# Will this change to a Trainium2 kernel pass its check?

The kernel runs 3 model parts in a row (loftr, citri, dsdec) on the 8 cores of one Trainium2 chip. It is written with Tile and Bass and kept as a source tree under src/, which a build step joins into one file. The check builds it, runs it in the instruction-level simulator with the race detector on, and compares the outputs with a reference. The source before the change passes.

## The change

~~~diff
--- a/src/citri/pair.py
+++ b/src/citri/pair.py
@@ -3,12 +3,12 @@
 HALF = 16
 def norm(k):
     with solo(k, "pair", k.a.h3[:], k.a.h3p[:]):
-        exchange.to_partner(k, ((k.mark.h3, 1),), k.a.h3p[:], k.a.h3[:], k.pair.h3, k.pair.credit)
+        exchange.to_partner(k, ((k.mark.h3, 1),), k.a.h3p[:], k.a.h3[:], k.pair.h3, k.pair.credit, dbg=k.dbg[0])
         k.nc.gpsimd.nop().then_inc(k.mark.pair, 1)
     k.tc.no_sync_barrier()
 def parts(k, n):
     with solo(k, "parts", k.a.psend[:], k.a.precv[:]):
-        exchange.to_partner(k, ((k.pair.credit, HALF), (k.act, n.act)), k.a.precv[:], k.a.psend[:], k.pair.parts)
+        exchange.to_partner(k, ((k.pair.credit, HALF), (k.act, n.act)), k.a.precv[:], k.a.psend[:], k.pair.parts, dbg=k.dbg[1])
         k.nc.gpsimd.nop().then_inc(k.mark.parts, 1)
     k.tc.no_sync_barrier()
 
--- a/src/common/exchange.py
+++ b/src/common/exchange.py
@@ -1,4 +1,4 @@
-from src.common.cores import CHIP_ARMS, engines, target
+from src.common.cores import BY_CORE, CHIP_ARMS, engines, target
 EVERY = [list(range(8))]
 def broadcast(tc, *moves, before=None):
     with tc.collective(replica_groups=EVERY, shared_outs=[dst for dst, _, _ in moves], sems=len(moves)) as cc:
@@ -9,7 +9,7 @@
             cc.wait_inc(recv, inc, acquire=[dst])
         return cc.last_trigger
 GATHER = dict(repeat="R p f -> S p R f")
-def to_partner(k, ready, dst, src, there, credit=None):
+def to_partner(k, ready, dst, src, there, credit=None, dbg=None):
     pool = k.nc.gpsimd
     for arm in pool.switch_core_id(n=CHIP_ARMS):
         other = target(arm, arm.logical % 8 ^ 1)
@@ -19,4 +19,9 @@
         pool.remote_dma(dst, src, remote_sem=there, local_sem=k.sent.pair, **other)
         if credit:
             pool.remote_sem_update(remote_sem=credit, local_sem=k.sent.pair, **other)
+        rank = arm.logical % 8
+        if rank:
+            pool.remote_sem_update(remote_sem=dbg[rank], local_sem=k.dbgs, **target(arm, 0))
+            for i in range(1, 8):
+                pool.nop().then_inc(dbg[i], engines(BY_CORE[i]))
 
--- a/src/common/kernel.py
+++ b/src/common/kernel.py
@@ -21,6 +21,8 @@
         self.small, self.fin, self.mark = sems("small", SMALL), sems("fin", SECTIONS), sems("mark", MARKS)
         self.far, self.sent, self.own = sems("far", ROWS, fresh=True), sems("sent", ROWS + " pair"), sems("own", "y0 y1")
         self.pair = sems("pair", "credit h3 parts", fresh=True)
+        self.dbg = [[tc.alloc_semaphore(f"dbg{j}_{i}", fresh=True) for i in range(8)] for j in range(2)]
+        self.dbgs = tc.alloc_semaphore("dbgs")
         self.y0 = tc.nc.dram_tensor("y0_every", [1280, 512], BF)
         self.y1 = tc.nc.dram_tensor("y1_every", [1024, 1024], BF)
 
--- a/src/dsdec/final.py
+++ b/src/dsdec/final.py
@@ -6,7 +6,7 @@
     return n._replace(pool=n.pool + 1)
 def send(k, n):
     places = [[(k.a.fall[:, r, :], k.a.fs[:])] for r in range(8)]
-    rows.send(k, places, k.far.fs, k.sent.fs, ((k.dve, n.dve),), ((k.sent.y0, 3), (k.sent.y1, 2), (k.sent.fs, 1)))
+    rows.send(k, places, k.far.fs, k.sent.fs, ((k.dve, n.dve),), ((k.sent.y0, 3), (k.sent.y1, 2), (k.sent.fs, 1), (k.dbgs, 2)))
 def total(k, n):
     nc, a = k.nc, k.a
     o = a.fall[:].rearrange("p r (i t) -> p (r i) t", i=2)
--- a/src/schedule.py
+++ b/src/schedule.py
@@ -4,6 +4,7 @@
 from src.citri import out as out2
 from src.citri import plan as plan2
 from src.common import consts, rows, stream
+from src.common.cores import BY_CORE, engines
 from src.common.kernel import START
 from src.common.sections import close, section, solo
 from src.dsdec import cache, context, final, latent, scores, vectors, weights
@@ -82,6 +83,9 @@
     with section(k, "pair", "0123", plan2.PAIR, ("gate", 3, "e2s hid2 wup wgate", "4567")):
         stream.behind(k, 2)
         load3.latent(k)
+        for i in range(1, 8):
+            k.nc.sync.wait_ge(k.dbg[0][i], engines(BY_CORE[i]))
+            k.nc.sync.nop()
         n = vectors.pad(k, n, k.a.wgate)
         n = cache.keys(k, n, 4)
         n = cache.latents(k, n, 5, ((6, 7, 0),))
@@ -100,6 +104,9 @@
     with section(k, "gate", "01234567", plan3.GATE, ("kvs", 1, "kvs"), ("qs", 2, "qs"), ("y1r", 1, "y1r")):
         stream.behind(k, 3)
         stream.run(k, plan3.WUV, load3.third(k))
+        for i in range(1, 8):
+            k.nc.sync.wait_ge(k.dbg[1][i], engines(BY_CORE[i]))
+            k.nc.sync.nop()
         n = down.own(k, n, range(6))
         n = gate.excite(k, n)
         n = w = down.own(k, n, range(6, 8))
~~~

## Review

The diff gives to_partner in src/common/exchange.py a block that increments dbg[rank] on core 0 and then dbg[1] to dbg[7] locally by engines(BY_CORE[i]). This look reads the whole file: what does to_partner wait on, and under which arm does each local increment run?

~~~text
$ cat -n src/common/exchange.py | sed -n '1,40p'
1	from src.common.cores import CHIP_ARMS, engines, target
2	EVERY = [list(range(8))]
3	def broadcast(tc, *moves, before=None):
4	    with tc.collective(replica_groups=EVERY, shared_outs=[dst for dst, _, _ in moves], sems=len(moves)) as cc:
5	        if before:
6	            before()
7	        incs = [cc.remote_dma_broadcast_einops(dst, src, remote_sem=recv, **pattern) for (dst, src, pattern), recv in zip(moves, cc.sems)]
8	        for (dst, _, _), recv, inc in zip(moves, cc.sems, incs):
9	            cc.wait_inc(recv, inc, acquire=[dst])
10	        return cc.last_trigger
11	GATHER = dict(repeat="R p f -> S p R f")
12	def to_partner(k, ready, dst, src, there, credit=None):
13	    pool = k.nc.gpsimd
14	    for arm in pool.switch_core_id(n=CHIP_ARMS):
15	        other = target(arm, arm.logical % 8 ^ 1)
16	        assert engines(arm, arm.logical % 8 ^ 1) == 16
17	        for sem, value in ready:
18	            pool.wait_ge(sem, value)
19	        pool.remote_dma(dst, src, remote_sem=there, local_sem=k.sent.pair, **other)
20	        if credit:
21	            pool.remote_sem_update(remote_sem=credit, local_sem=k.sent.pair, **other)
~~~

Lines 12 to 21 show to_partner waiting on each ready pair before the remote_dma, inside every CHIP_ARMS arm; the new block follows line 21, and its local increments sit under if rank. From the import in line 1 this look opens src/common/cores.py: what do engines, target and CHIP_ARMS return, and what is BY_CORE?

~~~text
$ cat -n src/common/cores.py | sed -n '1,60p'
1	from concourse.libnrt import ArmIdentity
2	from concourse.replica_groups import get_dma_mask_from_physical
3	CHIP_ARMS = 128
4	ARMS = [ArmIdentity(k, n=CHIP_ARMS) for k in range(CHIP_ARMS)]
5	BY_CORE = {arm.logical: arm for arm in ARMS}
6	def target(arm, rank):
7	    pa = BY_CORE[arm.logical - arm.logical % 8 + rank].pa
8	    return dict(pid=pa.pnc, routing_id=pa.rid, dma_engine_mask=get_dma_mask_from_physical(arm.pa.phys, pa.phys))
9	def engines(arm, rank=0):
10	    return bin(target(arm, rank)["dma_engine_mask"]).count("1")
11	def arrivals(count):
12	    (total,) = {sum(engines(BY_CORE[c + r]) for r in range(1, 8)) for c in range(0, CHIP_ARMS, 8)}
13	    return total * count
~~~

src/common/cores.py lines 5 to 10 show engines(arm, 0) counts the bits of the DMA mask towards rank 0, and BY_CORE maps logical number to arm. The final.py hunk adds (k.dbgs, 2) to rows.send: where are rows.send, the sent semaphores and local_sem defined or used in src, and who waits on them?

~~~text
$ grep -rnE 'def send|rows\.send|k\.sent|\.sent\b|local_sem|final\.send' src
src/schedule.py:154:        rows.send(k, out.places(k, k.y0), k.far.y0, k.sent.y0)
src/schedule.py:168:        rows.send(k, out2.places(k, k.y1), k.far.y1, k.sent.y1)
src/schedule.py:198:        final.send(k, d)
src/schedule.py:199:        k.nc.gpsimd.wait_ge(k.sent.pair, 48)
src/common/rows.py:6:def send(k, places, far, sent, ready=(), ends=()):
src/common/rows.py:14:                pool.remote_dma(dst, src, remote_sem=far, local_sem=sent, **target(arm, 0))
src/common/exchange.py:19:        pool.remote_dma(dst, src, remote_sem=there, local_sem=k.sent.pair, **other)
src/common/exchange.py:21:            pool.remote_sem_update(remote_sem=credit, local_sem=k.sent.pair, **other)
src/common/kernel.py:22:        self.far, self.sent, self.own = sems("far", ROWS, fresh=True), sems("sent", ROWS + " pair"), sems("own", "y0 y1")
src/dsdec/final.py:7:def send(k, n):
src/dsdec/final.py:9:    rows.send(k, places, k.far.fs, k.sent.fs, ((k.dve, n.dve),), ((k.sent.y0, 3), (k.sent.y1, 2), (k.sent.fs, 1)))
~~~

The grep places rows.send at src/common/rows.py line 6, with a remote_dma to rank 0 at line 14, and final.send's ends at final.py line 9. This look reads rows.py from its start: on which arms are the ends waited for, and by what multiple of engines does (k.dbgs, 2) count?

~~~text
$ cat -n src/common/rows.py | sed -n '1,30p'
1	from concourse import mybir
2	from src.common.cores import CHIP_ARMS, arrivals, engines, target
3	def keep(k, places, own):
4	    for dst, src in places[0]:
5	        k.nc.sync.dma_start(out=dst, in_=src).then_inc(own, 16)
6	def send(k, places, far, sent, ready=(), ends=()):
7	    pool = k.nc.gpsimd
8	    for arm in pool.switch_core_id(n=CHIP_ARMS):
9	        rank = arm.logical % 8
10	        if rank:
11	            for sem, value in ready:
12	                pool.wait_ge(sem, value)
13	            for dst, src in places[rank]:
14	                pool.remote_dma(dst, src, remote_sem=far, local_sem=sent, **target(arm, 0))
15	            pool.nop().then_inc(far, arrivals(len(places[rank])))
16	            for sem, count in ends:
17	                pool.wait_ge(sem, engines(arm) * count)
18	def landed(k, every, far, count, own, mark):
19	    sp = k.nc.sync
20	    sp.clobber_nop([sp.lower_ap(every[:, :])])
21	    for sem, value in ((far, arrivals(count)), own):
22	        sp.wait_ge(sem, value)
23	    sp.nop().then_inc(mark, 1)
24	def store(k, every, out, send=None):
25	    store = k.nc.sync.dma_start(out=out, in_=every, cond=k.nc.sync.partition_id() == 0, max_dma_last_dim=512)
26	    if send:
27	        order = mybir.DependencyInfo(mybir.DependencyClass.Sync, mybir.DependencyReason.DATA)
28	        k.tc.add_manual_dep(store.ins, send.ins.name, order, reason="behind the send")
29	    k.tc.no_sync_barrier()
~~~

rows.py lines 10 to 17 wait for the ends under if rank, by engines(arm) times the count, so rank 0 has no wait on dbgs. The schedule.py hunks put SP waits into the pair and gate sections; this look reads those: where does each new wait stand?

~~~text
$ cat -n src/schedule.py | sed -n '56,135p'
56	        stream.run(k, plan3.LAT[3], [*(load3.cache(k, b) for b in range(3, 6)), load3.keys(k)])
57	        n = cache.latents(k, n, 2, ((1, 6, 0),))
58	        consts.warm(k, 5, 16)
59	        n = state.total(k, n)
60	        n = query.mix(k, n)
61	        n = o = oproj.run(k, n)
62	        n = mlp.norm(k, n, *between(k, 3, (3, 4, 0, 0)))
63	        n = mlp.up(k, n)
64	        n = vectors.turn(k, n)
65	        n = mlp.down(k, n)
66	        stream.run(k, plan1.WMUP, load.weights(k, "w_mup", "w_mdown"))
67	        stream.run(k, plan2.WUP, load2.second(k, o.pe))
68	        down.bias(k)
69	        n, ready = conv.edges(k, n)
70	        n = conv.run(k, n, ready, lambda n: out.copy(k, out.turn(k, n), n.pe + 1, k.mark.y0r))
71	        c = n.pe
72	        n = vectors.blank(k, n)
73	        n = norm2.run(k, n, c, *between(k, 4, (4, 5, 0, 0)))
74	        k.nc.vector.wait_ge(k.dve, n.dve)
75	        k.nc.vector.nop().then_inc(k.mark.h3, 1)
76	        n = u = up.run(k, n, True)
77	        stream.run(k, plan3.WQ, load3.second(k, c))
78	        close(k, n, "dense")
79	    k.tc.no_sync_barrier()
80	    return n, [u.act - 3 + b for b in range(4)]
81	def half(k, n, free):
82	    with section(k, "pair", "0123", plan2.PAIR, ("gate", 3, "e2s hid2 wup wgate", "4567")):
83	        stream.behind(k, 2)
84	        load3.latent(k)
85	        n = vectors.pad(k, n, k.a.wgate)
86	        n = cache.keys(k, n, 4)
87	        n = cache.latents(k, n, 5, ((6, 7, 0),))
88	        before = n.act
89	        n = up.run(k, n, False, free, down.rows(k, n, before))
90	        n = n._replace(pe=n.pe + 1)
91	        n = gate.sums(k, n, k.mark.gate)
92	        m, act = n, n.act
93	        n = down.partial(k, n, range(1), act)
94	        n = gate.squeeze(k, n, k.mark.gate)
95	        n = down.partial(k, n, range(1, 8), act)
96	        close(k, n, "pair")
97	    return n
98	def third(k, n):
99	    a = k.a
100	    with section(k, "gate", "01234567", plan3.GATE, ("kvs", 1, "kvs"), ("qs", 2, "qs"), ("y1r", 1, "y1r")):
101	        stream.behind(k, 3)
102	        stream.run(k, plan3.WUV, load3.third(k))
103	        n = down.own(k, n, range(6))
104	        n = gate.excite(k, n)
105	        n = w = down.own(k, n, range(6, 8))
106	        n = gate.forward(k, n)
107	        n = f = query3.norm(k, n)
108	        n = h = down.scaled(k, n, w.pe)
109	        n = query3.project(k, n, f, k.mark.kvs)
110	        n = query3.absorb(k, n, k.mark.qs)
111	        k.nc.tensor.wait_ge(k.mark.qs, 2)
112	        n = g = down.gated(k, n, h.act)
113	        n = cache.rotary(k, n, (1, 2, 3))
114	        n = out2.turn(k, n, g.dve, k.mark.y1r)
115	        close(k, n, "gate")
116	    return n
117	def fourth(k, n):
118	    with section(k, "attend", "0123456", plan3.ATTEND, ("mixs", 1, "mixs")):
119	        stream.behind(k, 4)
120	        stream.run(k, plan3.WO, load3.fourth(k))
121	        n = p = scores.pack(k, n)
122	        n = final.blank(k, n)
123	        n = vectors.pad(k, n, k.a.wupg)
124	        k.nc.tensor.wait_ge(k.act, p.act)
125	        k.nc.tensor.wait_ge(k.dve, p.dve)
126	        n = u = scores.past(k, n, 0, range(5))
127	        n = latent.norm(k, n)
128	        n = scores.past(k, n, 1, range(2))
129	        n = m = weights.maximum(k, n._replace(dve=n.dve), 0, u.pe)
130	        n = r = latent.rotary(k, n, m.dve - 3)
131	        n = e = weights.powers(k, n, 0, m.dve)
132	        n = scores.new(k, n, r.dve)
133	        n = v = scores.past(k, n, 1, range(2, 5))
134	        n = q = weights.late(k, n, 0, n.dve)
135	        n = x = weights.maximum(k, n, 1, v.pe)
~~~

Lines 82 to 84 put the first new SP wait behind load3.latent, and lines 99 to 103 put the second behind the stream.run of load3.third; where pair.norm and pair.parts stand was not shown. This look reads on in src/schedule.py: in what order are the sections, pair.norm, pair.parts and the rows.send calls issued, and what follows final.send?

~~~text
$ cat -n src/schedule.py | sed -n '136,215p'
136	        n = f = weights.factors(k, n, 0, q.act)
137	        n = weights.powers(k, n, 1, x.dve)
138	        n = z = weights.late(k, n, 1, x.dve)
139	        n = weights.turn(k, n, 0, f.dve)
140	        n = g = weights.factors(k, n, 1, z.act)
141	        n = weights.turn(k, n, 1, g.dve)
142	        n = context.context(k, n)
143	        n = context.mix(k, n, k.mark.mixs)
144	        consts.warm(k, 3, 24)
145	        close(k, n, "attend")
146	    return n
147	def run(k):
148	    a = k.a
149	    n = first(k)
150	    state.gather(k)
151	    stream.release(k)
152	    n, free = second(k, n)
153	    with solo(k, "rows0", k.y0[:, :], a.y0r[:]):
154	        rows.send(k, out.places(k, k.y0), k.far.y0, k.sent.y0)
155	        k.nc.gpsimd.nop().then_inc(k.mark.rows0, 1)
156	    k.tc.no_sync_barrier()
157	    pair.norm(k)
158	    stream.release(k)
159	    n = half(k, n, free)
160	    gate.gather(k)
161	    stream.release(k)
162	    pair.parts(k, n)
163	    got = []
164	    query3.scatter(k, lambda: got.append(third(k, n)))
165	    (n,) = got
166	    stream.release(k)
167	    with solo(k, "rows1", k.y1[:, :], a.y1r[:]):
168	        rows.send(k, out2.places(k, k.y1), k.far.y1, k.sent.y1)
169	        k.nc.gpsimd.nop().then_inc(k.mark.rows1, 1)
170	    k.tc.no_sync_barrier()
171	    with solo(k, "y0", k.y0[:, :], a.y0r[:]):
172	        rows.keep(k, out.places(k, k.y0), k.own.y0)
173	        rows.landed(k, k.y0, k.far.y0, 3, (k.own.y0, 48), k.mark.y0)
174	    rows.store(k, k.y0[:, :], k.outs[0][:, :])
175	    n = fourth(k, n)
176	    with solo(k, "y1", k.y1[:, :], a.y1r[:]):
177	        rows.keep(k, out2.places(k, k.y1), k.own.y1)
178	        rows.landed(k, k.y1, k.far.y1, 2, (k.own.y1, 32), k.mark.y1)
179	    sent = oproj3.gather_mix(k)
180	    rows.store(k, k.y1[0:512, :], k.outs[1][0:512, :], sent)
181	    with section(k, "project", "34", plan3.PROJECT, ("os", 1, "os")):
182	        n = oproj3.oproj(k, n, k.mark.os)
183	        consts.warm(k, 3, 32)
184	        close(k, n, "project")
185	    oproj3.gather_o(k)
186	    stream.release(k)
187	    with section(k, "mlp", "2356", plan3.MLP, ("hid3", 1, "hid3")):
188	        stream.behind(k, 5)
189	        stream.run(k, plan3.WDOWN, load3.sixth(k))
190	        n = mlp3.norm(k, n)
191	        n = mlp3.gate(k, n, k.mark.hid3)
192	        consts.warm(k, 6, 24)
193	        close(k, n, "mlp")
194	    sent = mlp3.gather_hidden(k)
195	    rows.store(k, k.y1[512:1024, :], k.outs[1][512:1024, :], sent)
196	    with section(k, "final", "01234", plan3.FINAL, *((f"out{q}", 1, f"y2r{q}") for q in range(4))):
197	        n = d = down3.down(k, n)
198	        final.send(k, d)
199	        k.nc.gpsimd.wait_ge(k.sent.pair, 48)
200	        consts.warm(k, 1, 30)
201	        n = final.total(k, n)
202	        close(k, n, "final")
203	    for q in range(4):
204	        (k.nc.sync if q % 2 else k.nc.scalar).dma_start(out=k.outs[2][:, q * 512:q * 512 + 512], in_=k.a.y2r[q][:])
~~~

The order is rows0, pair.norm, half, gate.gather, pair.parts, then third inside query3.scatter; final.send runs in the last section at line 198, with the sent.pair wait of 48 at line 199. This look opens src/common/sections.py, imported in the diff's context: how do section and solo order SP and Pool, and do they clear any semaphore?

~~~text
$ cat -n src/common/sections.py | sed -n '1,60p'
1	CLOSERS = 4
2	def section(k, name, banks, names, *ready):
3	    done = {(getattr(k.fin, name), CLOSERS): k.a.pick(names, banks)} | {(getattr(k.mark, m), value): k.a.pick(*what) for m, value, *what in ready}
4	    return k.tc.tile_critical(name=name, done=done)
5	def solo(k, mark, *tensors):
6	    return k.tc.tile_critical(name=mark, done={(getattr(k.mark, mark), 1): list(tensors)})
7	def close(k, n, name):
8	    for engine, sem, count in ((k.nc.tensor, k.pe, n.pe), (k.nc.scalar, k.act, n.act), (k.nc.vector, k.dve, n.dve), (k.nc.gpsimd, k.pool, n.pool)):
9	        engine.wait_ge(sem, count)
10	        engine.nop().then_inc(getattr(k.fin, name), 1)
~~~

The schedule calls stream.behind at lines 83 and 101 and stream.run at line 102 ahead of the new SP waits, and stream.release stands between sections. This look opens src/common/stream.py, named by the import in the diff's context: which engines do release, behind and run use, and what do they wait for?

~~~text
$ cat -n src/common/stream.py | sed -n '1,60p'
1	from src.common.kernel import RING
2	def run(k, first, loads):
3	    sp = k.nc.sync
4	    for i, (out, src, credits) in enumerate(loads, first):
5	        if i >= RING:
6	            sp.wait_ge(k.ring[i % RING], 16 * (i // RING))
7	        for sem, value in credits:
8	            sp.wait_ge(sem, value)
9	        sp.dma_start(out=out, in_=src).then_inc(k.ring[i % RING], 16)
10	def landed(k, i):
11	    return k.ring[i % RING], 16 * (i // RING + 1)
12	def wait(engine, k, i):
13	    engine.wait_ge(*landed(k, i))
14	def release(k):
15	    k.tc.no_sync_barrier()
16	    k.nc.gpsimd.nop().then_inc(k.go, 1)
17	    k.tc.no_sync_barrier()
18	def behind(k, i):
19	    k.nc.sync.wait_ge(k.go, i)
~~~

sections.py lines 3 to 10 show tile_critical with done counts, and stream.py lines 14 to 19 show Pool raising go and SP waiting on it; neither file clears a semaphore. This look reads src/common/kernel.py, a file in the diff: how are the fresh semaphores made, how many are allocated, and what does START do?

~~~text
$ cat -n src/common/kernel.py | sed -n '1,50p'
1	from collections import namedtuple
2	from types import SimpleNamespace
3	from src.common.arena import Arena
4	from src.common.ops import BF
5	Counts = namedtuple("Counts", "pe act dve pool")
6	START = Counts(0, 0, 0, 0)
7	RING = 8
8	SMALL = "gains taps citri dsdec edge x0 x1 loftr keys values issued latent bdown"
9	SECTIONS = "state dense pair gate attend project mlp final"
10	MARKS = "state gate kvs qs mixs os hid3 pair y0 rows0 y0r y1r h3 parts rows1 y1 out0 out1 out2 out3"
11	ROWS = "y0 y1 fs"
12	class Kernel:
13	    def __init__(self, tc, ins, outs):
14	        def sems(kind, names, **options):
15	            return SimpleNamespace(**{n: tc.alloc_semaphore(f"{kind}_{n}", **options) for n in names.split()})
16	        self.tc, self.nc, self.ins, self.outs = tc, tc.nc, ins, outs
17	        self.a = Arena(tc.nc)
18	        self.pe, self.act, self.dve, self.pool = (tc.alloc_semaphore(f"at_{n}") for n in Counts._fields)
19	        self.ring = [tc.alloc_semaphore(f"ring{i}") for i in range(RING)]
20	        self.go = tc.alloc_semaphore("go")
21	        self.small, self.fin, self.mark = sems("small", SMALL), sems("fin", SECTIONS), sems("mark", MARKS)
22	        self.far, self.sent, self.own = sems("far", ROWS, fresh=True), sems("sent", ROWS + " pair"), sems("own", "y0 y1")
23	        self.pair = sems("pair", "credit h3 parts", fresh=True)
24	        self.y0 = tc.nc.dram_tensor("y0_every", [1280, 512], BF)
25	        self.y1 = tc.nc.dram_tensor("y1_every", [1024, 1024], BF)
~~~

kernel.py lines 15 to 23 show alloc_semaphore with fresh=True for far and pair but not for sent or mark; START is four zeroes. The change adds 16 fresh semaphores and dbgs. What do the library's lines on alloc_semaphore, fresh, the pool size and remote_sem_update say, and where do they stand?

~~~text
$ grep -rnE 'def alloc_semaphore|fresh|def remote_sem_update|[Oo]ut of semaphores|[Nn]ot enough semaphores|NUM_SEM|num_semaphores|free_semaphores|max_sem' lib/concourse
(library or docs, not printed)
~~~

The grep points to lib/concourse/tile_rust.pyi lines 734 to 751 for alloc_semaphore with fresh and for a count of fresh ids that can still be taken; remote_sem_update did not appear in the lines shown. What do these lines say of fresh ids and of clearing at context close?

~~~text
$ cat -n lib/concourse/tile_rust.pyi | sed -n '715,775p'
(library or docs, not printed)
~~~

tile_rust.pyi lines 734 to 747 say that a fresh id is none of those cleared while this context was open, and that an allocated semaphore is cleared at the context's close, or before that by free_semaphores within a critical section. Two points stay open: what do the docs say of remote_sem_update's increment and of the number of semaphores a core has?

~~~text
$ grep -rnE 'remote_sem_update|[0-9]{2,3} (hardware )?semaphores|semaphores per|semaphore ids|out of semaphores' docs
(library or docs, not printed)
~~~

The docs state 256 hardware semaphores per core; those lines did not give the increment of remote_sem_update. It follows from printed lines: HALF is 16, exchange.py line 16 asserts 16 engines, and schedule.py line 199 waits 48 for two DMAs and one credit update, so 16 each. Still open are what the library itself takes of the semaphores, and SP instructions in half's callees, which were not read.

## Verdict

1. The change adds signals beside the partner exchange: ranks 1 to 7 increment dbg[rank] on core 0, then raise their own dbg[1] to dbg[7] locally; SP waits for these in pair and gate.
2. Counts: dbg[i] on core 0 has sender i alone in the hunk; on another rank it has one local nop. Both match engines(BY_CORE[i]) if an update adds one per engine, as exchange.py 16, HALF and schedule.py 199 (48 = 3 x 16) indicate. Two lists keep the two exchanges apart.
3. Clear: tile_rust.pyi 734-747 covers fresh ids. Core 0's arrivals are awaited by SP. The local_sem dbgs is raised on ranks 1 to 7 by two updates and awaited there as engines(arm) x 2, inside if rank (rows.py 10-17); rank 0 neither raises it nor waits.
4. Deadlock, the heaviest risk: the first SP wait follows go 2 (stream.py 18-19), which Pool raises after pair.norm (schedule.py 157-158). Other cores' norm needs mark.h3 from second, issued earlier. The second wait needs parts, which waits for credit from norm and for half's act; parts is issued before third (162-164). No later SP load visible in those lines feeds half. SP work within half's callees was not read, so this stays partly open.
5. Memory accesses keep their waits. Sixteen dbg and one dbgs join a 256-semaphore core; the library's share is open. A pass is likely.

Forecast: passes.

## The check

~~~text
tile_stack_loftr_citri_dsdec.py: 49 modules, 1649 lines
Relative error of output 0 in the simulator: 2.717e-03
Relative error of output 1 in the simulator: 4.004e-03
Relative error of output 2 in the simulator: 4.575e-03
1 passed
~~~

## What the pass rests on

The changed kernel passed, with outputs within 4.6e-03 of the reference. The final.py hunk's (k.dbgs, 2) is the wait that lets ranks 1 to 7 end with dbgs settled before the clear at close. What do the library's lines say that the race detector reports as SemaphoreRace?

~~~text
$ grep -rnE 'SemaphoreRace|[Ss]emaphore race' lib/concourse
(library or docs, not printed)
~~~

Beside the race detector's own lines, the use of dbgs in the changed tree decides the patch. Which lines of src/ allocate, increment or wait for dbgs and dbg, and is final.py's wait the complete list of waits for dbgs?

~~~text
$ grep -rnE dbg src
src/citri/pair.py:6:        exchange.to_partner(k, ((k.mark.h3, 1),), k.a.h3p[:], k.a.h3[:], k.pair.h3, k.pair.credit, dbg=k.dbg[0])
src/citri/pair.py:11:        exchange.to_partner(k, ((k.pair.credit, HALF), (k.act, n.act)), k.a.precv[:], k.a.psend[:], k.pair.parts, dbg=k.dbg[1])
src/schedule.py:87:            k.nc.sync.wait_ge(k.dbg[0][i], engines(BY_CORE[i]))
src/schedule.py:108:            k.nc.sync.wait_ge(k.dbg[1][i], engines(BY_CORE[i]))
src/common/exchange.py:12:def to_partner(k, ready, dst, src, there, credit=None, dbg=None):
src/common/exchange.py:24:            pool.remote_sem_update(remote_sem=dbg[rank], local_sem=k.dbgs, **target(arm, 0))
src/common/exchange.py:26:                pool.nop().then_inc(dbg[i], engines(BY_CORE[i]))
src/common/kernel.py:24:        self.dbg = [[tc.alloc_semaphore(f"dbg{j}_{i}", fresh=True) for i in range(8)] for j in range(2)]
src/common/kernel.py:25:        self.dbgs = tc.alloc_semaphore("dbgs")
src/dsdec/final.py:9:    rows.send(k, places, k.far.fs, k.sent.fs, ((k.dve, n.dve),), ((k.sent.y0, 3), (k.sent.y1, 2), (k.sent.fs, 1), (k.dbgs, 2)))
~~~

The first result named SemaphoreRace in a few places and gave no rule for it; the second shows that final.py line 9 holds the complete list of waits for dbgs in src/, against the increments of exchange.py line 24. This patch takes that wait away and asks whether the race detector finds the clear of dbgs unordered.

The wait for (k.dbgs, 2) in src/dsdec/final.py line 9, which rows.send issues on ranks 1 to 7, orders the sender's completion increments from the two remote_sem_update instructions with what follows on Pool on that core. dbgs is cleared when the context closes, and no other line of src/ waits for it. Without the wait the local increments have likely arrived long before the clear, but nothing on the core states that order, so the race detector should reject the clear on ranks 1 to 7.

~~~diff
--- a/src/dsdec/final.py
+++ b/src/dsdec/final.py
@@ -6,7 +6,7 @@
     return n._replace(pool=n.pool + 1)
 def send(k, n):
     places = [[(k.a.fall[:, r, :], k.a.fs[:])] for r in range(8)]
-    rows.send(k, places, k.far.fs, k.sent.fs, ((k.dve, n.dve),), ((k.sent.y0, 3), (k.sent.y1, 2), (k.sent.fs, 1), (k.dbgs, 2)))
+    rows.send(k, places, k.far.fs, k.sent.fs, ((k.dve, n.dve),), ((k.sent.y0, 3), (k.sent.y1, 2), (k.sent.fs, 1)))
 def total(k, n):
     nc, a = k.nc, k.a
     o = a.fall[:].rearrange("p r (i t) -> p (r i) t", i=2)
~~~

Semaphore race: the build should succeed, and the race detector should raise SemaphoreRace on dbgs on a core of rank 1 to 7, between the remote update's local increment and the clear at close.

~~~text
tile_stack_loftr_citri_dsdec.py: 49 modules, 1649 lines
E   concourse.bass_interp.WorkerRaceCondition: Worker process crashed during simulation: 2 (exit code 1), 3 (exit code 1), 4 (exit code 1), 5 (exit code 1), 6 (exit code 1), 7 (exit code 1), 8 (exit code 1)
E   Worker 2 raised bass_rust.SemaphoreRace: Pool (I-8261) clears semaphore 183:dbgs from 32 to 0 but is not ordered after these increments of it, which may then land after it:
E     Pool (I-2049) (incremented it to 16)
E     Pool (I-3810) (incremented it to 32)
E   (The other workers' errors are in this exception's `raised`, and on stderr.)
1 failed
~~~

## Why

In src/common/exchange.py the new remote_sem_update, which ranks 1 to 7 send to core 0 in each of the two exchanges, also raises the sender's own semaphore dbgs, and Pool later clears it. The wait for (k.dbgs, 2) in src/dsdec/final.py, which rows.send issues on Pool under if rank, orders both increments before that clear. With it the kernel passed; without it worker 2, core 1, raised SemaphoreRace: the clear of dbgs from 32 to 0 was not ordered after the increments to 16 and 32. The runs do not isolate the two dbg lists, the local nops or the SP waits in src/schedule.py. In these runs the kernel held where Pool waited for both dbgs increments before clearing it, and failed where these increments stayed and that wait was taken away.

Read before the verdict: src/common/exchange.py:1-40, src/common/cores.py:1-60, src/common/rows.py:1-30, src/schedule.py:56-135, src/schedule.py:136-215, src/common/sections.py:1-60, src/common/stream.py:1-60, src/common/kernel.py:1-50, lib/concourse/tile_rust.pyi:715-775.
